# Will this change to a Trainium2 kernel pass its check?

The kernel runs 3 model parts in a row (nemotron, olmoe, olmo) on the 8 cores of one Trainium2 chip. It is written with Tile and Bass and kept as a source tree under src/, which a build step joins into one file. The check builds it, runs it in the instruction-level simulator with the race detector on, and compares the outputs with a reference. The source before the change passes.

## The change

~~~diff
--- a/src/nemotron/finish.py
+++ b/src/nemotron/finish.py
@@ -12,10 +12,10 @@
     L.all_next = L.sums.tile([TA, NEXT_Q * CHUNK], BF16, "all_next")
     L.all_rest = L.sums.tile([TA, LATE_D], BF16, "all_rest")
     L.all_last = L.sums.tile([2 * TB, ALL_Q // 2 * CHUNK], BF16, "all_last")
-    area = L.results
-    L.rows_next = area.tile([SPREAD, NEXT_Q * CHUNK], BF16, "rows_next")
-    L.late_a = area.tile([TA, LATE_D], BF16, "late_a")
+    L.rows_next = L.results.tile([SPREAD, NEXT_Q * CHUNK], BF16, "rows_next")
+    area = L.area("late")
     L.late_b = area.tile([2 * TB, ALL_Q // 2 * CHUNK], BF16, "late_b")
+    L.late_a = [one.tile([TA, CHUNK], BF16, f"late_a{k}") for k, one in enumerate((area, L.area("more_late")))]
 def fetch_residual(L):
     nc, pid = L.nc.gpsimd, L.nc.gpsimd.partition_id()
     L.x2_a = L.hidden.tile([128, NO, CORES, SPREAD], BF16, "x2_a")
@@ -63,10 +63,10 @@
     x.give((x.tile[:], L.rows_next[0:SPREAD:STEP]), pattern=STACKED[2])
 def sum_rest(L):
     for k, q in enumerate(range(NEXT_Q, ALL_Q)):
-        ps, cols = L.bank("sum_rest", k)[0:OWN_A], slice(CHUNK * k, CHUNK * (k + 1))
+        ps = L.bank("sum_rest", k)[0:OWN_A]
         open_sum(L, ps, q, lambda n, r: L.x2_a[:, n, r, ::STEP])
-        add_rows(L, ps, L.constants.rowsel[:, :, 0], L.all_rest, cols)
-        move_rows(L.nc, k, L.late_a[0:OWN_A, cols], ps, bias=L.c_own[0:OWN_A, 1:2])
+        add_rows(L, ps, L.constants.rowsel[:, :, 0], L.all_rest, slice(CHUNK * k, CHUNK * (k + 1)))
+        move_rows(L.nc, k, L.late_a[k][0:OWN_A], ps, bias=L.c_own[0:OWN_A, 1:2])
 def sum_last(L):
     for j in range(ALL_Q // 2):
         bank, cols = L.bank("sum_last", j), slice(CHUNK * j, CHUNK * (j + 1))
@@ -80,8 +80,8 @@
 class Rest:
     def __init__(self, L, x):
         self.L, self.x = L, x
-        self.outs = [L.late_a, L.late_b]
-        self.slots = 1 + 3
+        self.outs = [*L.late_a, L.late_b]
+        self.slots = 1 + 4
     def send(self):
         sum_rest(self.L)
         sum_last(self.L)
@@ -94,14 +94,15 @@
     halves = [slice(TB * odd, TB * (odd + 1)) for odd in range(2)]
     L.exchange.scatter(*[(L.all_last[rows], L.part_last[rows]) for rows in halves], pattern=ROW_SLICES)
 def collect(L, sent):
-    pieces = [Piece(lambda r: L.late_a[OWN_A * r : OWN_A * (r + 1)], L.late_a[0:OWN_A], [L.late_a[:]])]
-    for first in (0, TB):
-        place = lambda r, first=first: L.late_b[first + OWN_B * r : first + OWN_B * (r + 1)]
-        pieces.append(Piece(place, place(0), [L.late_b[:]]))
+    pieces = []
+    for tile, first, own in [(late, 0, OWN_A) for late in L.late_a] + [(L.late_b, first, OWN_B) for first in (0, TB)]:
+        place = lambda r, tile=tile, first=first, own=own: tile[first + own * r : first + own * (r + 1)]
+        pieces.append(Piece(place, place(0), [tile[:]]))
     L.exchange.to_rank0(pieces, using=NEAR_ENGINES, sent=sent, last=True)
 def store(L, x):
     next_d = NEXT_Q * CHUNK
-    moves = [(L.out[0:TA, 0:next_d], x.tile[:]), (L.out[0:TA, next_d:], L.late_a[:])]
+    moves = [(L.out[0:TA, 0:next_d], x.tile[:])]
+    moves += [(L.out[0:TA, next_d + CHUNK * k : next_d + CHUNK * (k + 1)], late[:]) for k, late in enumerate(L.late_a)]
     chunks = L.out[TA:T].rearrange("t (j odd c) -> odd t j c", odd=2, c=CHUNK)
     for odd in range(2):
         moves.append((chunks[odd], L.late_b[TB * odd : TB * (odd + 1)].rearrange("t (j c) -> t j c", c=CHUNK)))
--- a/src/nemotron/plan.py
+++ b/src/nemotron/plan.py
@@ -20,7 +20,9 @@
     "rows2": Span(34560, 3456, ("q",)),
     "hidden": Span(38016, 12192, ("q",)),
     "sums": Span(52992, 18432, ("o",)),
-    "results": Span(0, 9280, ("mix",)),
+    "results": Span(0, 4160, ("mix",)),
+    "late": Span(177920, 4096, ("down",)),
+    "more_late": Span(206464, 1024),
 }
 BANKS = {
     "idle_x": 7, "idle_c": 7, "c_row": 6, "xt": (0, 1, 2, 3, 4, 5, 6), "b_a": 7, "idle_halves": 6,
--- a/src/olmoe/config.py
+++ b/src/olmoe/config.py
@@ -19,7 +19,7 @@
 NEG = -1.0e30
 BARRIER = "olmoe"
 EARLY_GATES = 2
-GATES_BETWEEN_ROWS = 2
+LATE_UPS, GATES_BETWEEN_ROWS = 1, 1
 WARM = {"x": 6, "gain": 1, "rms": 6, "q": 0, "sums": 8, "rows": 6, "x2": 20, "up": 8, "hidden": 46}
 SHARDS = {name: BY_COLUMN for name in ("w_q", "w_k", "w_v")} | {
     "w_o": BY_ROW, "g_qn": BY_ENTRY, "g_kn": BY_ENTRY, "w_gate": BY_MATRIX, "w_up": BY_MATRIX,
--- a/src/olmoe/plan.py
+++ b/src/olmoe/plan.py
@@ -22,12 +22,12 @@
     "team": Span(71424, 4096, ("qkvo",)),
     "gathered": Span(169728, 4096, ("over_x",)),
     "junk": Span(173824, 4096, ("over_x",)),
-    "hidden": Span(200320, 7168, ("over_work",)),
+    "hidden": Span(200320, 7168, ("over_work", "nemotron.more_late")),
     "down": Span(104192, 65536, ("first_gates", "first_ups")),
     "tail": Span(83712, 2048, ("over_weights",)),
     "y": Span(173824, 1024, ("junk",)),
     "full": Span(75520, 8192, ("over_weights",)),
-    "results": Span(177920, 4096, ("nemotron.down",)),
+    "results": Span(177920, 4096, ("nemotron.late",)),
 }
 BANKS = {"psum": (0, 1, 2, 3, 4), "idle": 5, "y": (6, 7), "over_y": 6}
 class Olmoe(Layer):
--- a/src/olmoe/schedule.py
+++ b/src/olmoe/schedule.py
@@ -4,7 +4,7 @@
 from src.common.handover import Handover
 from src.common.stream import short
 from src.olmoe import attention, constants, experts, finish, outproj, overflow, routing, weights
-from src.olmoe.config import BARRIER, D, DC, DT, EARLY_GATES, F, GATES_BETWEEN_ROWS, T, TEAM
+from src.olmoe.config import BARRIER, D, DC, DT, EARLY_GATES, F, GATES_BETWEEN_ROWS, LATE_UPS, T, TEAM
 from src.olmoe.down import down
 def receive(L):
     return Handover(L.exchange, L.area("x"), [T, D], "x")
@@ -17,7 +17,7 @@
     L.first = weights.gate_up_loads(L, 0)
     L.stream.issue("olmoe_early", [weights.row_loads(L), *short(q_k_v), w_o, *short(L.first[:EARLY_GATES])])
 def second_loads(L):
-    L.stream.issue("olmoe_first", short(L.first[EARLY_GATES:]))
+    L.stream.issue("olmoe_first", short(L.first[EARLY_GATES:-LATE_UPS]))
 def take_x(L, x):
     L.keep_warm("x")
     constants.spread_input_gain(L)
@@ -48,7 +48,8 @@
         attention.attend(L)
         rows_ready = outproj.send_partial_rows(L)
         gates = short(weights.gate_up_loads(L, 1, ("w_gate",)))
-        L.stream.issue("olmoe_gate", gates[:GATES_BETWEEN_ROWS], after=rows_ready)
+        between_rows = short(L.first[-LATE_UPS:]) + gates[:GATES_BETWEEN_ROWS]
+        L.stream.issue("olmoe_between_rows", between_rows, after=rows_ready)
         constants.spread_gates(L)
         constants.spread_expert_gain(L)
         routing.assign_slots(L)
@@ -56,9 +57,9 @@
         overflow.count_tokens(L)
         L.keep_warm("rows")
         rows_ready = outproj.send_residual_rows(L, x)
-        L.stream.issue("olmoe_late_gate", gates[GATES_BETWEEN_ROWS:], after=rows_ready)
+        ups = short(weights.gate_up_loads(L, 1, ("w_up",)))
+        L.stream.issue("olmoe_second", gates[GATES_BETWEEN_ROWS:] + ups, after=rows_ready)
         rest.store()
-        L.stream.issue("olmoe_up", short(weights.gate_up_loads(L, 1, ("w_up",))))
         L.keep_warm("x2")
 def multiply_experts(L, rows):
     L.hid_all = L.area("team").tile([128, TEAM, F], BF16, "hid_all")
~~~

## Review

No result has been printed yet; the change moves late_a and late_b to new spans named late and more_late, and reorders weight loads in olmoe. Which files make up the source tree?

~~~text
$ wc -l src/*
     1 src/NAME
   206 src/build.py
    35 src/common/activations.py
    90 src/common/arena.py
    20 src/common/base.py
    46 src/common/constants.py
   126 src/common/exchange.py
    20 src/common/handover.py
    42 src/common/layer.py
    30 src/common/matmul.py
    33 src/common/norms.py
    16 src/common/order.py
    48 src/common/pipeline.py
    25 src/common/routes.py
    17 src/common/rows.py
    45 src/common/stream.py
    21 src/main.py
   125 src/nemotron/attention.py
    29 src/nemotron/config.py
    45 src/nemotron/constants.py
    67 src/nemotron/ffn.py
   108 src/nemotron/finish.py
   121 src/nemotron/norm1.py
    42 src/nemotron/norm2.py
    38 src/nemotron/oproj.py
    38 src/nemotron/plan.py
    65 src/nemotron/qkv.py
    68 src/nemotron/schedule.py
    55 src/nemotron/weights.py
    62 src/olmo/attention.py
    31 src/olmo/config.py
    57 src/olmo/constants.py
    68 src/olmo/mlp.py
    56 src/olmo/oproj.py
    27 src/olmo/out.py
    30 src/olmo/plan.py
    52 src/olmo/qkv.py
   108 src/olmo/schedule.py
    50 src/olmo/weights.py
   104 src/olmoe/attention.py
    27 src/olmoe/config.py
    58 src/olmoe/constants.py
    56 src/olmoe/down.py
    69 src/olmoe/experts.py
    21 src/olmoe/finish.py
    18 src/olmoe/outproj.py
    83 src/olmoe/overflow.py
    40 src/olmoe/plan.py
    49 src/olmoe/routing.py
    85 src/olmoe/schedule.py
    40 src/olmoe/weights.py
    35 src/schedule.py
  2848 total
~~~

The listing showed the source files, among them src/common/arena.py with 90 lines, which by its name likely places the spans. How does the arena turn a Span with its list of names into addresses?

~~~text
$ cat -n src/common/arena.py | sed -n '1,80p'
1	from contextlib import contextmanager
2	from typing import NamedTuple
3	from concourse import mybir
4	from src.common.base import F32
5	TOP = 210944
6	BANKS = 8
7	BANK = 2048
8	class Span(NamedTuple):
9	    start: int
10	    size: int
11	    over: tuple = ()
12	    @property
13	    def end(self):
14	        return self.start + self.size
15	class Plan(NamedTuple):
16	    spans: dict
17	    banks: dict
18	def width(shape, dtype):
19	    n = mybir.dt.size(dtype)
20	    for k in shape[1:]:
21	        n *= k
22	    return -(-n // 32) * 32
23	def merge(constants, **layers):
24	    full = lambda layer, name: name if "." in name else f"{layer}.{name}"
25	    spans = {
26	        full(layer, name): span._replace(over=tuple(full(layer, one) for one in span.over))
27	        for layer, (spans, _) in layers.items()
28	        for name, span in spans.items()
29	    }
30	    banks = {full(layer, name): bank for layer, (_, banks) in layers.items() for name, bank in banks.items()}
31	    return Plan(spans | {"constants": constants}, banks)
32	def check(plan):
33	    names = list(plan.spans)
34	    for k, name in enumerate(names):
35	        span, before, todo = plan.spans[name], set(), [*plan.spans[name].over]
36	        while todo:
37	            one = todo.pop()
38	            assert one in names[:k], f"{name} lies over {one}, which the plan does not list ahead of it"
39	            if one not in before:
40	                before.add(one)
41	                todo += plan.spans[one].over
42	        assert span.end <= TOP, f"{name} ends {span.end - TOP} bytes above SBUF"
43	        for other in names[:k]:
44	            shared = min(span.end, plan.spans[other].end) - max(span.start, plan.spans[other].start)
45	            assert shared <= 0 or other in before, f"{name} and {other} share {shared} bytes"
46	    for name, banks in plan.banks.items():
47	        every = [banks] if isinstance(banks, int) else [*banks.values()] if isinstance(banks, dict) else banks
48	        assert all(bank in range(BANKS) for bank in every), f"{name} is in a bank that PSUM does not have"
49	class Area:
50	    def __init__(self, sbuf, name, span):
51	        self.sbuf, self.name, self.span, self.next = sbuf, name, span, 0
52	    def tile(self, shape, dtype, name, at=None):
53	        place = self.next if at is None else at
54	        end = place + width(shape, dtype)
55	        if at is None:
56	            self.next = end
57	        assert end <= self.span.size, f"{self.name} is {end - self.span.size} bytes too small for {name}"
58	        return self.sbuf.tile(shape, dtype, name=name, offset=self.span.start + place)
59	class Slots:
60	    def __init__(self, area, shape, dtype):
61	        self.area, self.shape, self.dtype, self.turn = area, shape, dtype, 0
62	        self.count = area.span.size // width(shape, dtype)
63	    def tile(self, name):
64	        at = self.turn % self.count * width(self.shape, self.dtype)
65	        self.turn += 1
66	        return self.area.tile(self.shape, self.dtype, name, at=at)
67	class Ring:
68	    def __init__(self, arena, name):
69	        self.arena, self.name, self.turn = arena, name, 0
70	    def next(self):
71	        self.turn += 1
72	        return (self.turn - 1) % len(self.arena.plan.banks[self.name])
73	    def tile(self, shape, dtype, name="ps"):
74	        return self.arena.bank(self.name, self.next(), dtype, shape, name)
75	class Arena:
76	    def __init__(self, sbuf, psum, plan):
77	        check(plan)
78	        self.sbuf, self.psum, self.plan = sbuf, psum, plan
79	    def area(self, name):
80	        return Area(self.sbuf, name, self.plan.spans[name])
~~~

The listing of files also showed src/nemotron/plan.py with 38 lines, the file in which the change edits results and adds late and more_late. Which spans lie there and which names does each follow?

~~~text
$ cat -n src/nemotron/plan.py | sed -n '1,38p'
1	from src.common.arena import Span
2	from src.common.layer import Layer
3	from src.nemotron.config import WARM
4	SPANS = {
5	    "x": Span(0, 12288),
6	    "u": Span(12288, 9984),
7	    "kv": Span(22272, 12288),
8	    "q": Span(34560, 18432),
9	    "o": Span(52992, 18432),
10	    "up": Span(71424, 55296),
11	    "early": Span(163584, 6656),
12	    "heads": Span(170240, 8544),
13	    "down": Span(126720, 55296, ("early", "heads")),
14	    "keep": Span(182016, 1472),
15	    "mid": Span(183488, 7264),
16	    "attention": Span(190752, 10816),
17	    "mix": Span(0, 9216, ("x",)),
18	    "x2": Span(12288, 9216, ("u",)),
19	    "h2": Span(22272, 9984, ("kv",)),
20	    "rows2": Span(34560, 3456, ("q",)),
21	    "hidden": Span(38016, 12192, ("q",)),
22	    "sums": Span(52992, 18432, ("o",)),
23	    "results": Span(0, 9280, ("mix",)),
24	}
25	BANKS = {
26	    "idle_x": 7, "idle_c": 7, "c_row": 6, "xt": (0, 1, 2, 3, 4, 5, 6), "b_a": 7, "idle_halves": 6,
27	    "kk": 7, "z": (5, 6, 4), "zv": 2, "tabs": 3, "rstd": 3, "rep1": 0,
28	    "gains_k": 1, "gains_q": 7, "gains_v": 3, "kr": 2, "vp": 3,
29	    "scores": (1, 0, 7), "probs": (1, 0, 7), "mixed": (5, 6, 3), "idle_heads": 2, "idle_last_head": 2, "c_bc": 4,
30	    "gb2": 3, "x2": (3, 4, 6), "sums": 5, "idle_w_o": 7, "tot": 7, "rep2": 4,
31	    "idle_up": 6, "up": (0, 1, 2, 5, 6), "gains_up": 3, "own_c": 7,
32	    "next": (3, 4, 7, 0), "rest": (2, 5), "last": (6, 1, 3),
33	    "sum_next": (4, 7, 0, 2), "sum_rest": (5, 6), "sum_last": (7, 5, 6),
34	}
35	class Nemotron(Layer):
36	    name = "nemotron"
37	    areas = ("keep", "mid", "attention", "up", "hidden", "sums", "results")
38	    idle_matmuls, idle_columns = WARM, 128
~~~

The listing of files also showed src/olmoe/plan.py with 40 lines, where the change edits hidden and results. Which olmoe spans overlap the byte ranges 177920 to 182016 and 206464 to 207488?

~~~text
$ cat -n src/olmoe/plan.py | sed -n '1,40p'
1	from src.common.arena import Span
2	from src.common.layer import Layer
3	from src.olmoe.config import WARM
4	SPANS = {
5	    "const": Span(194816, 5504, ("nemotron.attention",)),
6	    "seeds": Span(200320, 2048, ("nemotron.attention",)),
7	    "rows": Span(202368, 4096),
8	    "qkvo": Span(71424, 32768, ("nemotron.up",)),
9	    "first_gates": Span(104192, 32768, ("nemotron.up", "nemotron.down")),
10	    "first_ups": Span(136960, 32768, ("nemotron.down",)),
11	    "x": Span(190720, 4096, ("nemotron.mid", "nemotron.attention")),
12	    "inbox": Span(182016, 8704, ("nemotron.keep", "nemotron.mid", "nemotron.attention")),
13	    "xt": Span(28448, 8192, ("nemotron.h2", "nemotron.rows2")),
14	    "attention": Span(9280, 19168, ("nemotron.x", "nemotron.x2", "nemotron.h2")),
15	    "partial": Span(169728, 8192, ("nemotron.down",)),
16	    "second_gates": Span(36640, 32768, ("nemotron.rows2", "nemotron.hidden", "nemotron.sums")),
17	    "second_ups": Span(0, 32768, ("xt", "attention", "nemotron.results")),
18	    "over_weights": Span(75520, 20480, ("qkvo",)),
19	    "over_every": Span(96000, 8192, ("qkvo",)),
20	    "over_x": Span(169728, 8192, ("partial",)),
21	    "over_work": Span(200320, 4160, ("seeds", "rows")),
22	    "team": Span(71424, 4096, ("qkvo",)),
23	    "gathered": Span(169728, 4096, ("over_x",)),
24	    "junk": Span(173824, 4096, ("over_x",)),
25	    "hidden": Span(200320, 7168, ("over_work",)),
26	    "down": Span(104192, 65536, ("first_gates", "first_ups")),
27	    "tail": Span(83712, 2048, ("over_weights",)),
28	    "y": Span(173824, 1024, ("junk",)),
29	    "full": Span(75520, 8192, ("over_weights",)),
30	    "results": Span(177920, 4096, ("nemotron.down",)),
31	}
32	BANKS = {"psum": (0, 1, 2, 3, 4), "idle": 5, "y": (6, 7), "over_y": 6}
33	class Olmoe(Layer):
34	    name = "olmoe"
35	    areas = ("const", "attention", "inbox", "hidden")
36	    rings = ("psum",)
37	    idle_matmuls = WARM
38	    def __init__(self, program, out):
39	        super().__init__(program, out)
40	        self.pid_act = self.nc.scalar.partition_id()
~~~

The listing of files also showed src/olmoe/schedule.py with 85 lines, where the change moves weight loads. In what order are the loads issued, and what comes between them and the store of the rest?

~~~text
$ cat -n src/olmoe/schedule.py | sed -n '1,80p'
1	from src.common.base import BF16, F32
2	from src.common.constants import clear
3	from src.common.exchange import Box
4	from src.common.handover import Handover
5	from src.common.stream import short
6	from src.olmoe import attention, constants, experts, finish, outproj, overflow, routing, weights
7	from src.olmoe.config import BARRIER, D, DC, DT, EARLY_GATES, F, GATES_BETWEEN_ROWS, T, TEAM
8	from src.olmoe.down import down
9	def receive(L):
10	    return Handover(L.exchange, L.area("x"), [T, D], "x")
11	def prepare(L):
12	    constants.make_constants(L)
13	    constants.finish_constants(L)
14	def first_loads(L):
15	    L.gate_up = {}
16	    *q_k_v, w_o = weights.attention_loads(L)
17	    L.first = weights.gate_up_loads(L, 0)
18	    L.stream.issue("olmoe_early", [weights.row_loads(L), *short(q_k_v), w_o, *short(L.first[:EARLY_GATES])])
19	def second_loads(L):
20	    L.stream.issue("olmoe_first", short(L.first[EARLY_GATES:]))
21	def take_x(L, x):
22	    L.keep_warm("x")
23	    constants.spread_input_gain(L)
24	    L.keep_warm("gain")
25	    attention.transpose_x(L, x)
26	    attention.input_rms(L, x)
27	def attend(L, x, rest):
28	    L.sums = Box("sums", [2, T], F32, L.attention, L.inbox, stacked=True)
29	    L.x2 = L.inbox.tile([T, D], BF16, "x2")
30	    L.parts = L.inbox.tile([128, D], BF16, "parts")
31	    with L.exchange.block(3 + rest.slots, [L.sums.every, L.parts, L.x2, *rest.outs], barrier=BARRIER):
32	        L.keep_warm("rms")
33	        L.ps_qk, L.ps_v = L.psum.tile([T, 2, DC], F32), L.psum.tile([T, DC], F32)
34	        L.st = L.attention.tile([T, 2], F32, "st")
35	        attention.project(L, L.ps_qk[:, 0], L.w_q)
36	        L.keep_warm("q")
37	        attention.row_sum(L, 0)
38	        attention.project(L, L.ps_qk[:, 1], L.w_k)
39	        attention.row_sum(L, 1)
40	        attention.rotation_tables(L)
41	        attention.send_row_sums(L)
42	        attention.rotate(L)
43	        attention.project(L, L.ps_v[:], L.w_v)
44	        attention.value_rows(L)
45	        attention.raw_scores(L)
46	        rest.send()
47	        attention.norm_factors(L)
48	        attention.attend(L)
49	        rows_ready = outproj.send_partial_rows(L)
50	        gates = short(weights.gate_up_loads(L, 1, ("w_gate",)))
51	        L.stream.issue("olmoe_gate", gates[:GATES_BETWEEN_ROWS], after=rows_ready)
52	        constants.spread_gates(L)
53	        constants.spread_expert_gain(L)
54	        routing.assign_slots(L)
55	        routing.slots_on_partitions(L)
56	        overflow.count_tokens(L)
57	        L.keep_warm("rows")
58	        rows_ready = outproj.send_residual_rows(L, x)
59	        L.stream.issue("olmoe_late_gate", gates[GATES_BETWEEN_ROWS:], after=rows_ready)
60	        rest.store()
61	        L.stream.issue("olmoe_up", short(weights.gate_up_loads(L, 1, ("w_up",))))
62	        L.keep_warm("x2")
63	def multiply_experts(L, rows):
64	    L.hid_all = L.area("team").tile([128, TEAM, F], BF16, "hid_all")
65	    overflow.overflow(L)
66	    area = L.area("full")
67	    L.full = [[area.tile([T, DT], BF16, f"full{t}{m}") for m in range(TEAM)] for t in range(2)]
68	    halves = [t for team in L.full for t in team]
69	    for t in halves:
70	        clear(L.nc.gpsimd, t[:])
71	    L.exchange.open(2 + TEAM, [L.hid_all, rows.tile, *halves], barrier=BARRIER)
72	    experts.gather_tokens(L)
73	    experts.token_rms(L)
74	    experts.gate_up_half(L, 0, wait=lambda: None)
75	    L.stream.issue("olmoe_down", short(weights.down_loads(L)))
76	    routing.slot_scales(L)
77	    experts.gate_up_half(L, 1, wait=lambda: L.keep_warm("up"))
78	    experts.hidden_rows(L)
79	    experts.exchange_hidden(L)
80	    L.keep_warm("hidden")
~~~

The arena checks overlap through over-lists transitively and rejects tiles that outgrow a span. Second_ups covers bytes 0 to 32768, including results. How does src/nemotron/finish.py size and write late_a, late_b and rows_next?

~~~text
$ cat -n src/nemotron/finish.py | sed -n '1,80p'
1	from src.common.base import ALU, BF16, CORES, F32
2	from src.common.constants import clear, fold
3	from src.common.exchange import ROW_SLICES, STACKED, Piece, Sent
4	from src.common.handover import store_on_rank0
5	from src.common.matmul import open_with, product
6	from src.common.pipeline import move_rows
7	from src.common.routes import NEAR_ENGINES, STEP
8	from src.nemotron.config import ALL_Q, CHUNK, KT, LATE_D, NEXT_Q, NO, OWN_A, OWN_B, T, TA, TB, TH
9	import concourse.bass as bass
10	SPREAD = OWN_A * STEP
11	def results(L):
12	    L.all_next = L.sums.tile([TA, NEXT_Q * CHUNK], BF16, "all_next")
13	    L.all_rest = L.sums.tile([TA, LATE_D], BF16, "all_rest")
14	    L.all_last = L.sums.tile([2 * TB, ALL_Q // 2 * CHUNK], BF16, "all_last")
15	    area = L.results
16	    L.rows_next = area.tile([SPREAD, NEXT_Q * CHUNK], BF16, "rows_next")
17	    L.late_a = area.tile([TA, LATE_D], BF16, "late_a")
18	    L.late_b = area.tile([2 * TB, ALL_Q // 2 * CHUNK], BF16, "late_b")
19	def fetch_residual(L):
20	    nc, pid = L.nc.gpsimd, L.nc.gpsimd.partition_id()
21	    L.x2_a = L.hidden.tile([128, NO, CORES, SPREAD], BF16, "x2_a")
22	    L.x2_b = L.hidden.tile([128, NO, CORES, OWN_B], BF16, "x2_b")
23	    L.c_row = L.hidden.tile([TH + 1, 3, SPREAD], BF16, "c_row")
24	    clear(nc, L.x2_a[:].rearrange("p n r t -> p (n r t)"))
25	    clear(nc, L.c_row[TH : TH + 1].rearrange("p k t -> p (k t)"))
26	    first, last = bass.ds(pid * OWN_A, OWN_A), bass.ds(pid * OWN_B + TA, OWN_B)
27	    c, out = L.idc[TH : TH + 1].rearrange("p a t -> p (a t)"), L.c_row[TH : TH + 1]
28	    for place, tokens in (
29	        (out[:, 0, ::STEP], first), (out[:, 1, 0:OWN_A], first),
30	        (out[:, 2, 0:OWN_B], last), (out[:, 2, TB : TB + OWN_B], last),
31	    ):
32	        nc.tensor_copy(place, c[:, tokens])
33	    for n in range(NO):
34	        every = L.x2[n].every
35	        nc.tensor_copy(L.x2_a[:, n, :, ::STEP], every[:, :, first])
36	        nc.tensor_copy(L.x2_b[:, n], every[:, :, last])
37	def select_rows(L):
38	    L.constants.build_rows()
39	    L.select_b = L.results.tile([128, 2, OWN_B], BF16, "select_b")
40	    fold(L.nc, L.select_b[:], L.ident[:], "p (h r a) -> p h a r", h=2, r=CORES)
41	def own_c(L):
42	    ps = L.bank("own_c")
43	    for k in range(3):
44	        row, one = L.c_row[TH : TH + 1, k], L.ones[TH : TH + 1, 0:1]
45	        product(L.nc, ps[0:SPREAD, k : k + 1], row, one, start=k == 0, packed=True)
46	    L.c_own = L.results.tile([SPREAD, 3], F32, "c_own")
47	    L.nc.vector.tensor_scalar(out=L.c_own[:], in0=ps[0:SPREAD, 0:3], scalar1=-1.0, scalar2=None, op0=ALU.mult)
48	def open_sum(L, ps, q, own):
49	    tiles = range(4 * q, 4 * q + 4)
50	    places = [ps[:, 128 * m : 128 * (m + 1)] for m in range(4)]
51	    open_with(L.nc, places, [own(k % NO, k // NO) for k in tiles], L.ident[:])
52	def add_rows(L, ps, select, tile, cols):
53	    L.exchange.chain(ps, tile, [(select, tile[:, cols])], start=False, packed=True)
54	def sum_next(L):
55	    banks = [L.bank("sum_next", q)[0:SPREAD] for q in range(NEXT_Q)]
56	    for q, ps in enumerate(banks):
57	        open_sum(L, ps, q, lambda n, r: L.x2_a[:, n, r])
58	    for q, ps in enumerate(banks):
59	        cols = slice(CHUNK * q, CHUNK * (q + 1))
60	        add_rows(L, ps, L.constants.rowsel[:].rearrange("p a i -> p (a i)"), L.all_next, cols)
61	        move_rows(L.nc, q, L.rows_next[:, cols], ps, bias=L.c_own[:, 0:1])
62	def hand_over(L, x):
63	    x.give((x.tile[:], L.rows_next[0:SPREAD:STEP]), pattern=STACKED[2])
64	def sum_rest(L):
65	    for k, q in enumerate(range(NEXT_Q, ALL_Q)):
66	        ps, cols = L.bank("sum_rest", k)[0:OWN_A], slice(CHUNK * k, CHUNK * (k + 1))
67	        open_sum(L, ps, q, lambda n, r: L.x2_a[:, n, r, ::STEP])
68	        add_rows(L, ps, L.constants.rowsel[:, :, 0], L.all_rest, cols)
69	        move_rows(L.nc, k, L.late_a[0:OWN_A, cols], ps, bias=L.c_own[0:OWN_A, 1:2])
70	def sum_last(L):
71	    for j in range(ALL_Q // 2):
72	        bank, cols = L.bank("sum_last", j), slice(CHUNK * j, CHUNK * (j + 1))
73	        for odd in range(2):
74	            ps = bank[TB * odd : TB * odd + OWN_B]
75	            open_sum(L, ps, 2 * j + odd, lambda n, r: L.x2_b[:, n, r])
76	            add_rows(L, ps, L.select_b[:, odd], L.all_last, cols)
77	        for odd in range(2):
78	            rows = slice(TB * odd, TB * odd + OWN_B)
79	            move_rows(L.nc, odd, L.late_b[rows, cols], bank[rows], bias=L.c_own[rows, 2:3])
80	class Rest:
~~~

The over-lists name which older spans a newer one follows, while finish.py sizes rows_next and late_b in CHUNK units. What values do CHUNK, NEXT_Q, ALL_Q, LATE_D, TA and TB have in src/nemotron/config.py?

~~~text
$ cat -n src/nemotron/config.py | sed -n '1,29p'
1	from src.common.base import BY_COLUMN, BY_ROW, CORES
2	T = 192
3	D = 3072
4	ROT = 32
5	HEADS = 3
6	FF = 9216
7	KT = D // 128
8	NO = 3
9	FF_T = FF // CORES // 128
10	EPS = 1e-5
11	SCORE_SCALE = 0.088388348
12	MASKED = -(2.0**100)
13	TH = 96
14	TP = T + 128 - TH
15	C_COLS = 128
16	XB = 2
17	XC = KT // XB
18	TQ = 24
19	ON_ACT = (1, 4, 7, 9, 11)
20	N_DVE = 4
21	LATE_Q, LATE_V, LATE_UP = 4, 6, 2
22	TA, TB = 128, 64
23	OWN_A, OWN_B = TA // CORES, TB // CORES
24	CHUNK, NEXT_Q, ALL_Q = 512, 4, D // 512
25	LATE_D = D - NEXT_Q * CHUNK
26	DOWN_LOADS = (((0, 3, 6, 8, 9), (0, 4)), ((0, 5, 9), (4, 6)))
27	TOGETHER = 7
28	WARM = {"x": 80, "c": 6, "halves": 5, "heads": 4, "last_head": 10, "w_o": 26, "up": 44}
29	SHARDS = {name: BY_COLUMN for name in ("w_q", "w_k", "w_v", "w_o", "w_up")} | {"w_down": BY_ROW}
~~~

Results needs 4096 plus 32 plus 32 bytes, which equals its 4160. The olmoe schedule opens a block of 3 + rest.slots slots and passes rest.outs to it. How does src/common/exchange.py count slots, increments and waits?

~~~text
$ cat -n src/common/exchange.py | sed -n '1,80p'
1	from contextlib import ExitStack, contextmanager
2	from typing import Callable, NamedTuple
3	import concourse.bass as bass
4	from src.common.base import CORES, EVERYONE
5	from src.common.matmul import product
6	from src.common.order import no_wait_for
7	from src.common.routes import ALL_ENGINES, PORTS, address, arms, engines, port_rows
8	TO_SLOTS = "R p f -> S p R f"
9	STACKED = {2: "R p f -> S (R p) f", 3: "R p a f -> S (R p) a f"}
10	SLICES = "R p S f -> S p R f"
11	ROW_SLICES = "R (S a) f -> S (R a) f"
12	class Piece(NamedTuple):
13	    place: Callable
14	    mine: object
15	    whole: list
16	    senders: tuple = tuple(range(1, CORES))
17	class Box:
18	    def __init__(self, name, shape, dtype, outbox, inbox, stacked=False):
19	        rows, *rest = shape
20	        self.mine = outbox.tile(shape, dtype, f"{name}_mine")
21	        whole = [CORES * rows, *rest] if stacked else [rows, CORES, *rest]
22	        self.every = inbox.tile(whole, dtype, f"{name}_every")
23	        self.pattern = STACKED[len(shape)] if stacked else TO_SLOTS
24	class Exchange:
25	    def __init__(self, tc):
26	        self.tc = tc
27	        self.cc, self.slots = None, []
28	        self.sends = {}
29	    def open(self, slots, outs, barrier=None):
30	        shared = [t[:] for t in outs]
31	        self.stack = ExitStack()
32	        self.cc = self.stack.enter_context(
33	            self.tc.collective(replica_groups=EVERYONE, shared_outs=shared, sems=slots, stream=barrier)
34	        )
35	        self.slots = list(self.cc.sems)
36	    def close(self):
37	        assert not self.slots, f"{len(self.slots)} slots too many"
38	        self.stack.close()
39	    @contextmanager
40	    def block(self, *args, **kwargs):
41	        self.open(*args, **kwargs)
42	        yield self
43	        self.close()
44	    def slot(self):
45	        return self.slots.pop(0)
46	    def _broadcast(self, dst, src, slot, **pattern):
47	        inc = self.cc.remote_dma_broadcast_einops(dst, src, remote_sem=slot, **pattern)
48	        self.sends.setdefault(dst.tensor.name, []).append(self.cc.last_trigger)
49	        return inc
50	    def share(self, box):
51	        self.gather((box.every[:], box.mine[:]), pattern=box.pattern)
52	    def gather(self, *pairs, pattern=TO_SLOTS):
53	        slot = self.slot()
54	        total = sum([self._broadcast(dst, src, slot, repeat=pattern) for dst, src in pairs])
55	        self.cc.wait_inc(slot, total, acquire=[dst for dst, _ in pairs])
56	    def scatter(self, *pairs, pattern=SLICES):
57	        for _ in self.scatter_by_steps(*pairs, pattern=pattern):
58	            pass
59	    def scatter_by_steps(self, *pairs, pattern=SLICES):
60	        slot, total = self.slot(), 0
61	        for dst, src in pairs:
62	            total += self._broadcast(dst, src, slot, rearrange=pattern)
63	            yield
64	        self.cc.wait_inc(slot, total, acquire=[dst for dst, _ in pairs])
65	    def to_rank0(self, pieces, using=ALL_ENGINES, by_port=False, sent=None, last=False):
66	        slots = [self.slot() for _ in pieces]
67	        if sent:
68	            sent.pieces += len(pieces)
69	        for arm, me in arms(self.tc):
70	            for piece, slot in zip(pieces, slots):
71	                if me in piece.senders and by_port:
72	                    self._send_by_port(arm, me, piece, slot)
73	                elif me in piece.senders:
74	                    self._send(arm, me, piece, slot, using, sent)
75	            if me == 0:
76	                for piece, slot in zip(pieces, slots):
77	                    total = sum((engines(arm, r, 0) & using).bit_count() for r in piece.senders)
78	                    self.cc.wait_inc(slot, total, acquire=piece.whole)
79	            elif last:
80	                ends = sent.pieces * (engines(arm, me, 0) & using).bit_count()
~~~

The first 80 lines of src/common/exchange.py showed one slot per piece and a send count of sent.pieces times engines. How do lines 80 to 126 end the senders' wait and which engines send?

~~~text
$ cat -n src/common/exchange.py | sed -n '80,126p'
80	                ends = sent.pieces * (engines(arm, me, 0) & using).bit_count()
81	                self.cc.wait_inc(sent.slot, ends, acquire_for_writing=[pieces[-1].mine], block_collective=True)
82	    def _send(self, arm, me, piece, slot, using, sent):
83	        to = address(arm, 0)
84	        self.cc.remote_dma(
85	            piece.place(me), piece.mine, remote_sem=slot, local_sem=sent and sent.slot, pid=to.pnc,
86	            routing_id=to.rid, dma_engine_mask=engines(arm, me, 0) & using,
87	        )
88	    def _send_by_port(self, arm, me, piece, slot):
89	        reach, out = engines(arm, me, 0), piece.place(me)
90	        transfers = []
91	        for engine in [q for q in range(PORTS) if reach >> q & 1]:
92	            ports = (engine,) if reach == ALL_ENGINES else (engine, engine ^ 4)
93	            moves = [
94	                ([piece.mine[rows]], [landing(arm, 0, out[rows], slot)]) for port in ports for rows in port_rows(port)
95	            ]
96	            transfers.append(bass.RemoteDMATransfer(dma_engine_mask=1 << engine, pieces=moves))
97	        self.cc.remote_dma_fused(transfers)
98	    def to_team(self, dst, src, team, engine_of):
99	        slot, busy = self.slot(), sorted({engine_of(port, half) for port in range(PORTS) for half in range(2)})
100	        for arm, rank in arms(self.tc):
101	            me, moves = rank % team, {engine: [] for engine in busy}
102	            for port in range(PORTS):
103	                for n in range(1, team):
104	                    for half, rows in enumerate(port_rows(port)):
105	                        there = landing(arm, rank - me + (n + me) % team, dst[rows, me], slot)
106	                        moves[engine_of(port, half)].append(([src[rows]], [there]))
107	            self.cc.remote_dma_fused(
108	                [bass.RemoteDMATransfer(dma_engine_mask=1 << engine, pieces=moves[engine]) for engine in busy]
109	            )
110	            self.cc.wait_inc(slot, len(busy) * (team - 1), acquire=[dst[:]])
111	    def sends_into(self, tile):
112	        return self.sends[tile[:].tensor.name]
113	    def read(self, inst, tile):
114	        why = "the receive semaphore covers the send to oneself"
115	        return no_wait_for(self.tc, inst, self.sends_into(tile), why)
116	    def chain(self, out, tile, pairs, start=True, stop=True, packed=False):
117	        for k, (lhsT, rhs) in enumerate(pairs):
118	            first, last = k == 0, k == len(pairs) - 1
119	            one = product(self.tc.nc, out, lhsT, rhs, start and first, stop and last, packed)
120	            self.read(one, tile)
121	class Sent:
122	    def __init__(self, exchange):
123	        self.slot, self.pieces = exchange.slot(), 0
124	def landing(arm, rank, ap, slot):
125	    there = address(arm, rank)
126	    return bass.Dst(ap, rid=there.rid, pnc=there.pnc, write_sem=slot.sem)
~~~

Line 81 of exchange.py acquires for writing only pieces[-1].mine, so late_a's source reads may be unguarded. The olmoe hidden span ends at 207488 and so contains more_late; the olmoe schedule calls experts.hidden_rows, and experts.py has 69 lines. In what order are the tiles of hidden taken there, and who writes them?

~~~text
$ cat -n src/olmoe/experts.py | sed -n '24,69p'
24	        on.drain(range(4), on.filled, scaled, lambda n: on.emptied, engine=nc.vector)
25	def token_rms(L):
26	    nc = L.nc
27	    junk = L.area("junk").tile([T, D], BF16, "sq_junk2")
28	    L.rstd2 = L.const.tile([T, 1], F32, "rstd2")
29	    row_rms(nc, L.rstd2[:], junk[:], L.x2[:], L.eps, D)
30	    nc.scalar.preload_act_table_set(SILU)
31	    L.x2_cols = L.hidden.tile([T, DT], BF16, "x2_cols")
32	    nc.scalar.copy(out=L.x2_cols[:], in_=L.x2[:, bass.ds(L.pid_act % TEAM * DT, DT)])
33	def gate_up_half(L, c, wait):
34	    if c == 0:
35	        L.ps_g, L.ps_u = L.psum.tile([128, F], F32), L.psum.tile([128, F], F32)
36	        L.ps_last = [L.psum.tile([128, F // 2], F32) for _ in range(2)]
37	    for n, (ps, w) in enumerate(((L.ps_g, "w_gate"), (L.ps_u, "w_up"))):
38	        if n:
39	            wait()
40	        alone = [(j, XC - 1, h) for h in range(2) for j in range(8)] if n and c else []
41	        order = [(j, e, h) for j in range(8) for e in range(XC) for h in range(2)]
42	        for j, e, h in [x for x in order if x not in alone] + alone:
43	            s, split = slice(CAP * e, CAP * (e + 1)), n == 1 and e == XC - 1
44	            if h and not split:
45	                continue
46	            cols = slice(F // 2 * h, F // 2 * (h + 1)) if split else slice(0, F)
47	            out, rows = (L.ps_last[h] if split else ps)[s, :], L.hT[2 * c + j // 4][:, j % 4, s]
48	            product(L.nc, out, rows, L.gate_up[w, e, c][:, j, cols], c == 0 and j == 0, c == 1 and j == 7)
49	def hidden_rows(L):
50	    nc = L.nc
51	    act = L.hidden.tile([128, F], F32, "act")
52	    silu(nc, act[:], L.ps_g[:], scale=L.r_slot[:])
53	    hid = L.hidden.tile([128, F], BF16, "hid")
54	    most, last = slice(0, CAP * (XC - 1)), slice(CAP * (XC - 1), CAP * XC)
55	    for rows, cols, ps in (
56	        (most, slice(0, F), L.ps_u),
57	        (last, slice(0, F // 2), L.ps_last[0]),
58	        (last, slice(F // 2, F), L.ps_last[1]),
59	    ):
60	        gated(nc, hid[rows, cols], act[rows, cols], ps[rows], L.gr_slot[rows])
61	    L.hidT = L.hidden.tile([128, 4, 128], BF16, "hidT")
62	    for n in range(2):
63	        ks = range(2 * n, 2 * n + 2)
64	        ps = L.psum.tile([128, 2, 128], BF16)
65	        transposed(nc, n, L.hidT[:, ks.start : ks.stop], ps[:], every_nth(hid, 4, ks), L.ident[:])
66	def exchange_hidden(L):
67	    src = L.hidT[:].rearrange("p k c -> p (k c)")
68	    L.nc.scalar.copy(out=L.hid_all[:, bass.ds(L.pid_act % TEAM, 1)], in_=src.unsqueeze(1))
69	    L.exchange.to_team(L.hid_all, src, TEAM, lambda port, half: port if port >= 4 else port + 8 + 4 * half)
~~~

The olmoe schedule also imports down from src/olmoe/down.py. Which tiles does it take from hidden, and what stands before the write to them?

~~~text
$ cat -n src/olmoe/down.py | sed -n '1,56p'
1	from src.common.base import BF16, F32
2	from src.common.matmul import chain, product, split, transpose_all
3	from src.common.pipeline import move
4	from src.olmoe.config import CAP, DT, HALF, T, TEAM, XC, XT
5	def down(L):
6	    nc = L.nc
7	    ps_y = [L.bank("y", n, shape=[T, HALF])[:] for n in range(2)]
8	    split(nc, ps_y, L.half_ident[:], L.x2_cols, start=True)
9	    split(nc, ps_y, L.ident[:], L.over)
10	    dns = [L.hidden.tile([128, DT], BF16, f"dn{n}") for n in range(2)]
11	    steps = last_expert_by_token(L)
12	    next(steps)
13	    for r in range(TEAM - 1):
14	        ps = L.psum.tile([128, DT], F32)
15	        for i in range(4):
16	            for x in range(XC):
17	                expert_rows(L, ps[:], r, x, i)
18	        if r == 0:
19	            by_token = next(steps)
20	        move(nc, r, dns[r % 2][:], ps[:])
21	        if r:
22	            add_tokens(L, ps_y, r - 1, dns[(r - 1) % 2])
23	    r = TEAM - 1
24	    ps = L.psum.tile([128, DT], F32)
25	    for i in range(4):
26	        for x in range(XC - 1):
27	            expert_rows(L, ps[:], r, x, i)
28	    add_tokens(L, ps_y, r - 1, dns[(r - 1) % 2])
29	    dn, rows = dns[r % 2], slice(0, CAP * (XC - 1))
30	    nc.vector.tensor_copy(out=dn[rows], in_=ps[rows])
31	    for i in range(4):
32	        split(nc, ps_y, by_token[:, i], L.w_down[XT - 1, i])
33	    split(nc, ps_y, L.put[rows, r], dn[rows], stop=True)
34	    L.y = L.area("y").tile([T, DT], BF16, "y")
35	    for n in range(2):
36	        move(nc, n, L.y[:, HALF * n : HALF * (n + 1)], ps_y[n])
37	def last_expert_by_token(L):
38	    nc, s = L.nc, slice(CAP * (XC - 1), CAP * XC)
39	    ps = L.psum.tile([128, 4, 128], BF16)
40	    sources = [L.hid_all[:, TEAM - 1, 128 * i + s.start : 128 * (i + 1)] for i in range(4)]
41	    transpose_all(nc, [ps[s, i] for i in range(4)], sources, L.ident[:])
42	    tail = L.area("tail")
43	    rows = tail.tile([128, 4, 128], BF16, "last_rows")
44	    nc.vector.tensor_copy(out=rows[s], in_=ps[s])
45	    yield
46	    ps = L.psum.tile([128, 4, T], F32)
47	    for i in range(4):
48	        chain(nc, ps[:, i], [(rows[s, i], L.put[s, TEAM - 1])])
49	    out = tail.tile([128, 4, T], BF16, "last_by_token")
50	    nc.scalar.copy(out=out[:], in_=ps[:])
51	    yield out
52	def expert_rows(L, ps, r, x, i):
53	    rows = L.hid_all[:, r, 128 * i + CAP * x : 128 * i + CAP * (x + 1)]
54	    product(L.nc, ps[CAP * x : CAP * (x + 1), :], rows, L.w_down[XC * r + x, i], i == 0, i == 3)
55	def add_tokens(L, ps_y, r, dn):
56	    split(L.nc, ps_y, L.put[:, r], dn, stop=(r == TEAM - 1))
~~~

The block in olmoe/schedule.py would now take 3 + 5 slots in place of 3 + 4, and the lines read did not show a limit. Which docs lines describe acquire_for_writing, block_collective, local_sem sources, collective slots or their limit?

~~~text
$ grep -rnE 'acquire_for_writing|block_collective|local_sem|shared_outs|sems=|done=' docs
(library or docs, not printed)
~~~

Two points stay open: the limit for 8 slots, and the unread src/olmoe/outproj.py. Does the check pass with late_a1 under dn1?

## Verdict

1. The change moves late_b and late_a0 over nemotron.down, late_a1 under olmoe.hidden, and second_ups ahead of rest.store.
2. Sizes: results 4096+32+32=4160; late 3072+1024=4096; more_late 1024. Over-lists cover the overlaps read (arena.py 43-45).
3. late over nemotron.down: the block lists *rest.outs in shared_outs.
4. second_ups now covers rows_next, c_own and select_b, not late tiles. The rows_next broadcast has no local_sem (exchange.py 47).
5. Weightiest: late_a sends use local_sem, but exchange.py 81 acquires only late_b. Now hidden holds 1024+2048+1024+1024+1024=6144 bytes before dn1, which thus overwrites late_a1. On the cores other than rank 0 the wait is executed (block_collective) for 4 pieces; it is traced ahead of the block with the same barrier that brings hid_all, and dn1 follows matmuls reading hid_all. Likely ordered across cores.
6. Open: the limit for 8 slots, and outproj.py; both likely harmless.

Forecast: passes.

## The check

~~~text
tile_stack_nemotron_olmoe_olmo_b.py: 50 modules, 2697 lines
Relative error of output 0 in the simulator: 6.171e-03
Relative error of output 1 in the simulator: 7.142e-03
Relative error of output 2 in the simulator: 8.684e-03
1 passed
~~~

## What the pass rests on

The changed kernel passed with relative errors 6.171e-03, 7.142e-03 and 8.684e-03, which answers that late_a1 under dn1 is safe in this run. The output does not show the slot limit itself or src/olmoe/outproj.py. What happens if late_a1 lies at bytes 4160 to 5184, inside second_ups, whose loads now stand ahead of rest.store in src/olmoe/schedule.py?

The change issues the second_ups loads before rest.store, so a late tile inside bytes 0 to 32768 would be overwritten before rank 0 stores it. Placing the late tiles outside those bytes is the guard. The patch puts more_late at 4160 to 5184, inside the first up tile, w_up0_1, and lists the overlap so that the arena accepts it. Tile should then order the store of late_a1 behind the load that precedes it in the source, which orders the accesses but leaves weights in the bytes, so the store should fail as a bad read.

~~~diff
--- a/src/nemotron/plan.py
+++ b/src/nemotron/plan.py
@@ -22,7 +22,7 @@
     "sums": Span(52992, 18432, ("o",)),
     "results": Span(0, 4160, ("mix",)),
     "late": Span(177920, 4096, ("down",)),
-    "more_late": Span(206464, 1024),
+    "more_late": Span(4160, 1024, ("mix",)),
 }
 BANKS = {
     "idle_x": 7, "idle_c": 7, "c_row": 6, "xt": (0, 1, 2, 3, 4, 5, 6), "b_a": 7, "idle_halves": 6,
--- a/src/olmoe/plan.py
+++ b/src/olmoe/plan.py
@@ -14,7 +14,7 @@
     "attention": Span(9280, 19168, ("nemotron.x", "nemotron.x2", "nemotron.h2")),
     "partial": Span(169728, 8192, ("nemotron.down",)),
     "second_gates": Span(36640, 32768, ("nemotron.rows2", "nemotron.hidden", "nemotron.sums")),
-    "second_ups": Span(0, 32768, ("xt", "attention", "nemotron.results")),
+    "second_ups": Span(0, 32768, ("xt", "attention", "nemotron.results", "nemotron.more_late")),
     "over_weights": Span(75520, 20480, ("qkvo",)),
     "over_every": Span(96000, 8192, ("qkvo",)),
     "over_x": Span(169728, 8192, ("partial",)),
~~~

Bad read: the build should succeed, and worker 1 likely crashes at the store in src/common/handover.py line 20, because late_a1's bytes should have been last written through w_up0_1. No race detector name is expected.

~~~text
tile_stack_nemotron_olmoe_olmo_b.py: 50 modules, 2697 lines
E   concourse.bass_interp.DeadlockException: Deadlock detected!
E   Tile w_up0_1_2860 (needed by I-5860, InstRemoteWaitInc from src/common/stream.py:31) is waiting for a slot of tag 'offset=0 bytes=8192 bufs=1 align_bytes=32' of pool 'sbuf' (bufs=1); live tiles on the bytes of that tag's free slots: late_a1_1683.
E   If tiles on the same bytes must be live at the same time, give one of them other bytes, for example with offset= or a larger ring window.
Core 0 deadlocked waiting for tile slot w_up0_1_2860 (space=SB, bytes=1048576, tag=Some("offset=0 bytes=8192 bufs=1 align_bytes=32_sbuf_95")) in I-5860
(cores stuck: [0]; every core's waits and its program are in check.log)
1 failed
~~~

## Why

The changed kernel issues the second_ups loads in src/olmoe/schedule.py before rest.store, and src/nemotron/plan.py puts late_a and late_b outside bytes 0 to 32768, which those loads fill. It passed. With the same load order and late_a1 moved to bytes 4160 to 5184, the build stopped: w_up0_1 waited for a slot while late_a1 was live on its bytes. The runs do not isolate what orders the reuse of late_a1's bytes by dn1.

The try slipped in expecting the load to go first and the store behind it to read badly; Tile's scheduler reported a deadlock at the build, so the 8 cores never ran.

In these runs, late tiles sharing w_up0_1's bytes held with rest.store traced before that load, late_a1 there failed with rest.store traced after, and late tiles on separate bytes held with it after.

Read before the verdict: src/common/arena.py:1-80, src/nemotron/plan.py:1-38, src/olmoe/plan.py:1-40, src/olmoe/schedule.py:1-80, src/nemotron/finish.py:1-80, src/nemotron/config.py:1-29, src/common/exchange.py:1-80, src/common/exchange.py:80-126, src/olmoe/experts.py:24-69, src/olmoe/down.py:1-56.
